# Will this change to a Trainium2 kernel pass its check?

The kernel runs 3 model parts in a row (pe, gru, lumina) on the 8 cores of one Trainium2 chip. It is written with Tile and Bass and kept as a source tree under src/, which a build step joins into one file. The check builds it, runs it in the instruction-level simulator with the race detector on, and compares the outputs with a reference. The source before the change passes.

## The change

~~~diff
--- a/src/common/banks.py
+++ b/src/common/banks.py
@@ -27,6 +27,7 @@
     ("angles", (7,), "l_in", "l_in", ()),
     ("pack", (0, 1, 2), "l_qkv", "l_qkv", ()),
     ("mean", (3, 4, 5), "l_qkv", "l_qkv", ()),
+    ("rows1_early", (3, 4), "l_qkv", "l_qkv", ("mean",)),
     ("l_v", (6, 7), "l_qkv", "l_qkv", ()),
     ("l_score", (0, 1, 2), "l_att", "l_att", ()),
     ("l_max", (3, 4, 5), "l_att", "l_att", ()),
@@ -36,7 +37,6 @@
     ("part", (0, 1, 2, 6), "l_wo", "l_wo", ()),
     ("sum", (7, 0), "l_wo", "l_wo", ("part",)),
     ("l_norm", (3, 4), "l_wo", "l_wo", ()),
-    ("rows1_early", (2, 3), "gru_out", "gru_out", ()),
     ("warm_wo2", (5,), "l_wo", "l_wo", ()),
     ("gate", (0, 2), "l_ff", "l_ff", ()),
     ("gated", (1, 6), "l_ff", "l_ff", ()),
--- a/src/gru/layer.py
+++ b/src/gru/layer.py
@@ -27,5 +27,5 @@
     steps.run(k, g, entry.spread, entry.last, between)
     tables.use(k, tables.ATTENTION)
     late = output.rows(k, g, 4, 2, banks.of("rows1_late")[0], [(k.dve, g.mul_n[5])], sb.g_y1[:, 1])
-    return g, late, lambda: output.rows(k, g, 0, 4, banks.of("rows1_early")[0], [(k.act, g.sig_z[5]), (k.act, g.sig_z[4])], sb.g_y1[:, 0])
+    return g, late, lambda: output.rows(k, g, 0, 4, banks.of("rows1_early")[0], [(k.act, k.act.n)], sb.g_y1[:, 0])
 
--- a/src/schedule.py
+++ b/src/schedule.py
@@ -23,19 +23,18 @@
     with passage(k, "project", plan.PROJECT_USE, (y0, y1)):
         ones = enter.blank(k)
         wide, narrow = mlp.rows(k, y)
-        first = early()[1]
         k.pe.after(k.dve, narrow)
         angles.make(k)
         k.x.arrived(k.pool, enter.NALL[1])
-        y1.send(k, 64, 32, sb.g_y1[0:32, 1], (k.act, late[1]))
-        y1.send(k, 0, 64, sb.g_y1[0:64, 0], (k.act, first))
         y0.send(k, 0, 128, sb.pe_y0n[:, 0], (k.act, wide))
         y0.send(k, 128, 32, sb.pe_y0n[0:32, 1], (k.dve, narrow))
         turns, v = lumina.project_heads(k, angles.mark, ones)
-        for out in (y1, y0):
-            out.arrived(k, k.sp)
+        y1.send(k, 64, 32, sb.g_y1[0:32, 1], (k.act, late[1]))
+        y1.send(k, 0, 64, sb.g_y1[0:64, 0], (k.act, early()[1]))
+        y0.arrived(k, k.sp)
+        y1.arrived(k, k.sp)
+    y0.store(k, k.outs[0], 10, 0)
     y1.store(k, k.outs[1], 6, 0)
-    y0.store(k, k.outs[0], 10, 0)
     with passage(k, "heads", plan.HEADS_USE):
         lumina.weigh_heads(k, turns, v)
     with passage(k, "middle", plan.MIDDLE_USE):
~~~

## Review

The diff moves the call of early() in src/schedule.py behind lumina.project_heads and changes its waits. What runs between the old and new places of early() in src/schedule.py?

~~~text
$ cat -n src/schedule.py | sed -n '1,60p'
1	from concourse import mybir
2	from src.common import banks, tables
3	from src.common.results import Rows
4	from src.common.sections import passage, trunk
5	from src.common.warm import warm
6	from src.gru import layer as gru
7	from src.lumina import enter, plan
8	from src.lumina import layer as lumina
9	from src.lumina import mlp as mlp_of_lumina
10	from src.pe import layer as pe
11	from src.pe import mlp
12	def run(k):
13	    with k.tc.manual_schedule(engines={mybir.EngineType.SP}):
14	        stages(k)
15	def stages(k):
16	    sb = k.sb
17	    y0, y1, y2 = Rows(k, "y0", 160, 1024), Rows(k, "y1", 96, 768), Rows(k, "y2", 32, 1536)
18	    with trunk(k, "trunk"):
19	        y, entry = pe.run(k)
20	        angles = lumina.Angles(k)
21	        g, late, early = gru.run(k, entry, [lambda: None, lambda: lumina.prefetch_late(k)])
22	        x = enter.norm_and_send(k, g, late)
23	    with passage(k, "project", plan.PROJECT_USE, (y0, y1)):
24	        ones = enter.blank(k)
25	        wide, narrow = mlp.rows(k, y)
26	        first = early()[1]
27	        k.pe.after(k.dve, narrow)
28	        angles.make(k)
29	        k.x.arrived(k.pool, enter.NALL[1])
30	        y1.send(k, 64, 32, sb.g_y1[0:32, 1], (k.act, late[1]))
31	        y1.send(k, 0, 64, sb.g_y1[0:64, 0], (k.act, first))
32	        y0.send(k, 0, 128, sb.pe_y0n[:, 0], (k.act, wide))
33	        y0.send(k, 128, 32, sb.pe_y0n[0:32, 1], (k.dve, narrow))
34	        turns, v = lumina.project_heads(k, angles.mark, ones)
35	        for out in (y1, y0):
36	            out.arrived(k, k.sp)
37	    y1.store(k, k.outs[1], 6, 0)
38	    y0.store(k, k.outs[0], 10, 0)
39	    with passage(k, "heads", plan.HEADS_USE):
40	        lumina.weigh_heads(k, turns, v)
41	    with passage(k, "middle", plan.MIDDLE_USE):
42	        x2 = lumina.middle(k, x)
43	        warm(k, banks.of("warm_wo2"), 12)
44	        tables.use(k, tables.SILU)
45	    with passage(k, "tail", plan.TAIL_USE, (y2,)):
46	        mlp_of_lumina.run(k, x2, lambda cols, ready: y2.send(k, 0, 32, sb.l_yn[:, cols], ready, cols=cols))
47	        k.x.departed(k.pool, k.x.sent)
48	        y2.arrived(k, k.sp)
49	    y2.store(k, k.outs[2], 2, 0)
~~~

The lines showed that mlp.rows, early(), angles.make and project_heads share the passage "project", opened with plan.PROJECT_USE, and that early comes from gru.run. The diff's "rows1_early" entry is in src/common/banks.py. Which stages and banks surround the new entry, and how does the tuple ("mean",) and the pair of stage names enter the bank check?

~~~text
$ cat -n src/common/banks.py | sed -n '1,80p'
1	from src.common.stages import STAGES
2	ROWS = (
3	    ("tile", (0, 1), "start", "qkv", ()),
4	    ("q", (2,), "start", "qkv", ()),
5	    ("k", (3,), "start", "qkv", ()),
6	    ("pair", (4, 5), "start", "qkv", ()),
7	    ("v", (6,), "start", "qkv", ()),
8	    ("spare", (7,), "start", "qkv", ()),
9	    ("max", (0, 1, 2, 3), "qkv", "att", ("tile", "q", "k")),
10	    ("score", (4, 5), "att", "att", ()),
11	    ("out", (6, 7), "att", "att", ()),
12	    ("own", (2, 3), "wo", "wo", ()),
13	    ("wo", (0, 1, 2, 3), "wo", "wo", ("own",)),
14	    ("norm", (4, 5), "wo", "wo", ()),
15	    ("mod", (7,), "wo", "up", ()),
16	    ("warm_wo", (6,), "wo", "wo", ()),
17	    ("up", (0, 1, 2, 3, 6, 7, 4, 5), "up", "up", ("mod",)),
18	    ("down", (0, 1, 2, 3), "down", "down", ()),
19	    ("rows0", (4, 7), "gru_out", "gru_out", ()),
20	    ("gate_a", (0, 1), "gru", "gru", ()),
21	    ("gate_b", (2, 3), "gru", "gru", ()),
22	    ("state", (5, 6), "down", "gru", ()),
23	    ("warm_gru", (7,), "gru", "gru", ()),
24	    ("rows1_late", (0, 1), "gru_out", "gru_out", ()),
25	    ("turn_x", (5,), "gru_out", "l_in", ()),
26	    ("turn_n", (6, 0), "gru_out", "l_in", ("rows1_late",)),
27	    ("angles", (7,), "l_in", "l_in", ()),
28	    ("pack", (0, 1, 2), "l_qkv", "l_qkv", ()),
29	    ("mean", (3, 4, 5), "l_qkv", "l_qkv", ()),
30	    ("l_v", (6, 7), "l_qkv", "l_qkv", ()),
31	    ("l_score", (0, 1, 2), "l_att", "l_att", ()),
32	    ("l_max", (3, 4, 5), "l_att", "l_att", ()),
33	    ("l_out", (3, 4, 5), "l_att", "l_att", ("l_max",)),
34	    ("l_row", (6, 7), "l_att", "l_att", ()),
35	    ("warm_att", (7,), "l_att", "l_att", ("l_row",)),
36	    ("part", (0, 1, 2, 6), "l_wo", "l_wo", ()),
37	    ("sum", (7, 0), "l_wo", "l_wo", ("part",)),
38	    ("l_norm", (3, 4), "l_wo", "l_wo", ()),
39	    ("rows1_early", (2, 3), "gru_out", "gru_out", ()),
40	    ("warm_wo2", (5,), "l_wo", "l_wo", ()),
41	    ("gate", (0, 2), "l_ff", "l_ff", ()),
42	    ("gated", (1, 6), "l_ff", "l_ff", ()),
43	    ("part2", (3, 4, 5, 7), "l_down", "l_down", ()),
44	    ("sum2", (0, 6), "l_down", "l_down", ()),
45	    ("rows2", (1, 2), "l_down", "l_down", ()),
46	)
47	def checked(rows):
48	    stage, table = STAGES.index, {}
49	    for i, (name, banks, first, last, _) in enumerate(rows):
50	        for other, others, a, b, _ in rows[:i]:
51	            meet = stage(first) <= stage(b) and stage(a) <= stage(last) and set(banks) & set(others)
52	            assert not meet or other in rows[i][4], (other, name)
53	        table[name] = banks
54	    return table
55	TABLE = checked(ROWS)
56	def of(name):
57	    banks = TABLE[name]
58	    return banks[0] if len(banks) == 1 else banks
~~~

The same lines left open what early() runs; the diff names output.rows in src/gru/layer.py. Where are output.rows, passage and project_heads defined?

~~~text
$ grep -rnE 'rows1_early|def rows|def passage|def project_heads|def send|def arrived|def store|g_y1|"mean"|PROJECT_USE|def after|import output|import.* norm|norm\.' src
src/pe/first.py:2:from src.pe import attention, norm, project
src/pe/first.py:15:    n, p, marks = norm.Norm(), project.Chunks(), {}
src/pe/first.py:21:            norm.stats(k, n, t, loads.x[t])
src/pe/first.py:22:            norm.rows(k, n, t)
src/pe/first.py:24:            norm.scale(k, n, t - 1)
src/pe/first.py:27:            norm.turn(k, n, t - 2, banks.of("tile"), project.BANK_SPARE, IDLE.get(t, 0))
src/pe/norm.py:16:def rows(k, s, t):
src/pe/output.py:1:from src.common import banks, norm, vectors
src/pe/output.py:45:    return norm.feature_norm(
src/pe/mlp.py:49:def rows(k, y):
src/gru/output.py:3:def rows(k, g, first, steps, bank, free, out):
src/gru/layer.py:29:    late = output.rows(k, g, 4, 2, banks.of("rows1_late")[0], [(k.dve, g.mul_n[5])], sb.g_y1[:, 1])
src/gru/layer.py:30:    return g, late, lambda: output.rows(k, g, 0, 4, banks.of("rows1_early")[0], [(k.act, g.sig_z[5]), (k.act, g.sig_z[4])], sb.g_y1[:, 0])
src/gru/plan.py:22:    ("g_y1", A0 + 30464, (P, 2, 768), BF, "gru", "l_wo"),
src/schedule.py:23:    with passage(k, "project", plan.PROJECT_USE, (y0, y1)):
src/schedule.py:30:        y1.send(k, 64, 32, sb.g_y1[0:32, 1], (k.act, late[1]))
src/schedule.py:31:        y1.send(k, 0, 64, sb.g_y1[0:64, 0], (k.act, first))
src/common/sections.py:5:def passage(k, name, uses, rows=()):
src/common/banks.py:29:    ("mean", (3, 4, 5), "l_qkv", "l_qkv", ()),
src/common/banks.py:39:    ("rows1_early", (2, 3), "gru_out", "gru_out", ()),
src/common/lines.py:15:    def after(self, line, value):
src/common/results.py:8:    def send(self, k, at, n, src, *ready, cols=slice(None)):
src/common/results.py:14:    def arrived(self, k, line):
src/common/results.py:19:    def store(self, k, out, blocks, first):
src/common/vectors.py:32:def rows_of(ap):
src/common/exchange.py:6:    def send(self, key, dst, src, behind=None, **pattern):
src/common/exchange.py:18:    def arrived(self, line, key):
src/lumina/reduce.py:11:def send(k, key, spreads, behind):
src/lumina/output.py:1:from src.common import banks, norm
src/lumina/output.py:38:    norm.short_norm(
src/lumina/layer.py:14:def project_heads(k, angles, ones):
src/lumina/project.py:1:from src.common import banks, norm, rope, vectors
src/lumina/project.py:4:BANKS, BANKS_MEAN, BANKS_V = banks.of("pack"), banks.of("mean"), banks.of("l_v")
src/lumina/project.py:29:    m = norm.root(k, BANKS_MEAN[i], TOKENS, mean, 1, sb.k_eps[:, 1:2], sb.l_ln[:, i], sb.l_rs[:, i])
src/lumina/plan.py:61:PROJECT_USE = (
src/lumina/plan.py:62:    "k_mats", "k_eps", "v_cols", "pe_y0", "pe_y0n", "g_w_o", "g_hC", "g_b_o", "g_y1", "l_angn", "l_angx", "l_cosT", "l_sinT", "l_mod", "l_g1",
src/lumina/mod.py:31:def send(k, mark, past):
src/lumina/enter.py:1:from src.common import banks, consts, norm, rope
src/lumina/enter.py:19:    y = sb.g_y1[0:32, 1]
src/lumina/enter.py:68:        marks.append((line, norm.affine(k, line, dst, sb.l_nall[:, :, c % XC], sb.l_g1[:, c : c + 1], mod.vector(k, SHIFT_A, c))))
(41 lines in all)
~~~

The banks file has "mean" on banks 3, 4 and 5 at l_qkv, and the new exemption lets rows1_early share 3 and 4. Line 3 of src/gru/output.py defines output.rows with arguments bank and free, as the grep printed. Which banks does it write, and what do its matmuls wait for?

~~~text
$ cat -n src/gru/output.py | sed -n '1,40p'
1	from src.common.names import P
2	from src.gru.config import FIRST_BLOCK, KC, SEQ
3	def rows(k, g, first, steps, bank, free, out):
4	    nc, sb = k.nc, k.sb
5	    n, x0 = steps * SEQ, SEQ * (FIRST_BLOCK + first)
6	    ps = sb.bank(bank, 2)[0:n]
7	    for line, mark in free:
8	        k.pe.after(line, mark)
9	    k.pe.after(k.dve, g.compact[first + steps - 1])
10	    for i in range(8):
11	        k.stream.wait(k.pe, f"g_w_o{i}")
12	    marks = []
13	    for at, width in ((0, 512), (512, 256)):
14	        cols = slice(at, at + width)
15	        for c in range(KC):
16	            lhs = sb.g_hC[:, c, first : first + steps].rearrange("p s b -> p (s b)")
17	            nc.tensor.matmul(ps[:, cols], lhsT=lhs, rhs=sb.g_w_o[:, c, cols], start=(c == 0), stop=False)
18	        for c in range(at // P, (at + width) // P):
19	            nc.tensor.matmul(ps[:, c * P : (c + 1) * P], lhsT=sb.pe_y0[:, c, x0 : x0 + n], rhs=sb.k_ident[:, :], start=False, stop=False)
20	        inst = nc.tensor.matmul(ps[:, cols], lhsT=sb.k_ones[0:1, 0:n], rhs=sb.g_b_o[:, cols], start=False, stop=True)
21	        k.act.after(k.pe, k.pe.mark(inst))
22	        marks.append(k.act.mark(nc.scalar.copy(out[0:n, cols], ps[:, cols])))
23	    return marks
~~~

The grep placed the use of banks.of("mean") at line 4 of src/lumina/project.py, with norm.root on BANKS_MEAN[i] at line 29. In what order, and on which engines, are the mean banks written there?

~~~text
$ cat -n src/lumina/project.py | sed -n '1,70p'
1	from src.common import banks, norm, rope, vectors
2	from src.common.names import ACT, ALU, P
3	from src.lumina.config import KC, ORDER, TILES, TOKENS
4	BANKS, BANKS_MEAN, BANKS_V = banks.of("pack"), banks.of("mean"), banks.of("l_v")
5	LOADS = (("l_qkv0",), ("l_qkv1",), ("l_qkv2", "l_qkv3"))
6	def packs(sb):
7	    low, high = slice(0, 64), slice(64, 128)
8	    return (
9	        ("lumina_gq", [(low, sb.l_qa[0:64, 0]), (high, sb.l_qa[0:64, 1])]),
10	        ("lumina_gk", [(low, sb.l_ka[0:64, 0]), (high, sb.l_ka[0:64, 1])]),
11	        ("lumina_gqk", [(low, sb.l_qa[0:64, 2]), (high, sb.l_ka[0:64, 2])]),
12	    )
13	def product(k, i, h):
14	    nc, sb = k.nc, k.sb
15	    ps = sb.bank(BANKS[i])[:, 0:TOKENS]
16	    for key in LOADS[i]:
17	        k.stream.wait(k.pe, key)
18	    for j, c in enumerate(ORDER):
19	        k.pe.after(*h[j])
20	        inst = nc.tensor.matmul(ps, lhsT=sb.l_w_qkv[:, c, i * P : (i + 1) * P], rhs=sb.l_hT[:, c], start=(j == 0), stop=(j == KC - 1))
21	    raw = k.pe.mark(inst)
22	    k.act.after(k.pe, raw)
23	    return raw, k.act.mark(nc.scalar.activation(out=sb.l_sq[:, i], in_=ps, func=ACT.Square))
24	def head_norm(k, i, raw, square, gain):
25	    nc, sb = k.nc, k.sb
26	    ms = sb.bank(BANKS_MEAN[i])[:, 0:TOKENS]
27	    k.pe.after(k.act, square)
28	    mean = k.pe.mark(nc.tensor.matmul(ms, lhsT=sb.k_head[:, :], rhs=sb.l_sq[:, i], start=True, stop=True))
29	    m = norm.root(k, BANKS_MEAN[i], TOKENS, mean, 1, sb.k_eps[:, 1:2], sb.l_ln[:, i], sb.l_rs[:, i])
30	    k.dve.after(k.pe, raw)
31	    k.dve.after(k.act, m)
32	    return k.dve.mark(nc.vector.scalar_tensor_tensor(out=sb.l_qg[:, i], in0=sb.bank(BANKS[i])[:, 0:TOKENS], scalar=vectors.col(k, gain), in1=sb.l_rs[:, i], op0=ALU.mult, op1=ALU.mult))
33	def values(k, t, h):
34	    nc, sb = k.nc, k.sb
35	    ps = sb.bank(BANKS_V[t])[:, 0:192]
36	    k.stream.wait(k.pe, "l_qkv4")
37	    for c in range(KC):
38	        inst = nc.tensor.matmul(ps, lhsT=sb.l_hT[:, c, t * P : (t + 1) * P], rhs=sb.l_w_qkv[:, c, 384:576], start=(c == 0), stop=(c == KC - 1))
39	    k.act.after(k.pe, k.pe.mark(inst))
40	    for head in range(3):
41	        at = 64 * (head % 2)
42	        inst = nc.scalar.copy(sb.l_va[:, t, head, at : at + 64], ps[:, 64 * head : 64 * head + 64])
43	    return k.act.mark(inst)
44	def run(k, h, tables, ones):
45	    sb = k.sb
46	    raws, squares, turns = {}, {}, {}
47	    plan = packs(sb)
48	    k.pe.after(k.act, tables)
49	    raws[0], squares[0] = product(k, 0, h)
50	    raws[1], squares[1] = product(k, 1, h)
51	    normed = {0: head_norm(k, 0, raws[0], squares[0], plan[0][0])}
52	    raws[2], squares[2] = product(k, 2, h)
53	    normed[1] = head_norm(k, 1, raws[1], squares[1], plan[1][0])
54	    k.act.after(k.dve, ones)
55	    values(k, 0, h)
56	    normed[2] = head_norm(k, 2, raws[2], squares[2], plan[2][0])
57	    for i in range(3):
58	        if i == 1:
59	            v = values(k, 1, h)
60	        k.dve.after(k.act, tables)
61	        turns[i] = rope.rotate(k, sb.l_qg[:, i], (k.dve, normed[i]), TOKENS, sb.l_cosT[:, :], sb.l_sinT[:, :], BANKS[i], (k.dve, normed[i]), sb.l_t1[:, i], sb.l_t2[:, i], plan[i][1])
62	    return turns, v
~~~

The grep put passage at line 5 of src/common/sections.py, and the diff moves early() behind lumina.project_heads in that passage. What does passage do with the uses and the rows on entry and on exit?

~~~text
$ cat -n src/common/sections.py | sed -n '1,40p'
1	from contextlib import contextmanager
2	def trunk(k, name):
3	    return k.tc.tile_critical(name=name)
4	@contextmanager
5	def passage(k, name, uses, rows=()):
6	    fin = k.tc.alloc_semaphore(f"fin_{name}")
7	    lines = (k.pe, k.act, k.dve, k.pool)
8	    done = {(fin, len(lines)): k.sb.whole(uses)}
9	    done |= {(r.got, 1): [r.buf[:, :, :]] for r in rows}
10	    with k.tc.tile_critical(name=name, done=done):
11	        yield
12	        for line in lines:
13	            line.after(line, line.n)
14	            line.e.nop().then_inc(fin, 1)
~~~

The grep put send, arrived and store of Rows in src/common/results.py, and the diff reorders these calls for y0 and y1. Which semaphores and waits does each use?

~~~text
$ cat -n src/common/results.py | sed -n '1,40p'
1	from src.common.names import BF, CORES
2	RUN = 2048
3	class Rows:
4	    def __init__(self, k, name, rows, width):
5	        self.name, self.pieces = name, []
6	        self.buf = k.nc.dram_tensor(f"rows_{name}", [CORES, rows, width], BF)
7	        self.got = k.tc.alloc_semaphore(f"got_{name}")
8	    def send(self, k, at, n, src, *ready, cols=slice(None)):
9	        key = f"{self.name}_{at}_{cols.start or 0}"
10	        for line, mark in ready:
11	            k.pool.after(line, mark)
12	        k.x.send(key, self.buf[:, at : at + n, cols], src, repeat="R p f -> S R p f")
13	        self.pieces.append(key)
14	    def arrived(self, k, line):
15	        for key in self.pieces:
16	            k.x.arrived(line, key)
17	        line.e.clobber_nop([line.e.lower_ap(self.buf[:, :, :])])
18	        line.e.nop().then_inc(self.got, 1)
19	    def store(self, k, out, blocks, first):
20	        n = CORES * 16
21	        dst = out[first * n : (first + blocks) * n, :].rearrange("(i c b) d -> i c (b d)", c=CORES, b=16)
22	        src = self.buf[:, 16 * first : 16 * (first + blocks), :].rearrange("c (i b) d -> i c (b d)", b=16)
23	        for i in range(blocks):
24	            k.nc.sync.dma_start(out=dst[i], in_=src[i], cond=k.pid < 1, max_dma_last_dim=RUN)
~~~

The rows lines show output.rows reads g_w_o, g_hC, g_b_o and pe_y0 on PE, now after project_heads instead of before it. Hazards: those bytes may be shared with l_sq, l_qg, l_qa or other l_ tiles; banks 3 and 4 against norm.root; the sends. src/lumina/plan.py was named by the grep. At which offsets and stages do the l_ tiles lie?

~~~text
$ cat -n src/lumina/plan.py | sed -n '1,80p'
1	from src.common.names import BF, F32, P
2	from src.pe.plan import A0
3	W0 = 68608
4	V0 = 4096
5	L0, L1 = A0, A0 + 29184 + 18048
6	ROWS = (
7	    ("l_w_qkv", W0, (P, 12, 576), BF, "down", "l_qkv"),
8	    ("l_w_o", W0 + 13824, (P, 2, 1536), BF, "down", "l_wo"),
9	    ("l_w_mod0", A0 + 29184, (P, 12, 640), BF, "wo", "wo"),
10	    ("l_w_mod3", A0 + 44544, (P, 12, 128), BF, "wo", "wo"),
11	    ("l_w_mod1", 4096, (P, 12, 256), BF, "att", "wo"),
12	    ("l_w_mod2", A0 + 20736, (P, 12, 128), BF, "wo", "wo"),
13	    ("l_w_gate", W0 + 47616, (P, 12, 512), BF, "gru", "l_ff"),
14	    ("l_w_up", W0 + 59904, (P, 12, 512), BF, "gru", "l_ff"),
15	    ("l_w_down", W0 + 72192, (P, 4, 1536), BF, "gru", "l_down"),
16	    ("l_silu", 3264, (P, 12), BF, "start", "wo"),
17	    ("l_modown", 3296, (P, 9), F32, "start", "gru"),
18	    ("l_mod", 3360, (P, 8, 9), F32, "start", "end"),
19	    ("l_g1", 3648, (P, 12), F32, "start", "end"),
20	    ("l_g2", 3712, (P, 12), F32, "start", "end"),
21	    ("l_th", 3776, (P, 12), F32, "start", "gru"),
22	    ("l_c0", 3872, (P, 12), F32, "start", "gru"),
23	    ("l_n", L0, (P, 768), BF, "l_in", "l_in"),
24	    ("l_nT", L0 + 1536, (P, 6, 32), BF, "l_in", "l_in"),
25	    ("l_nall", L0 + 7680, (P, 8, 6, 32), BF, "up", "l_in"),
26	    ("l_xT", L1, (P, 6, 32), BF, "l_in", "l_wo"),
27	    ("l_angx", W0 + 84480, (P, 8, 2, 32, 2), BF, "gru", "l_in"),
28	    ("l_angn", W0 + 86528, (P, 2, 2, 32), BF, "gru", "l_in"),
29	    ("l_cosT", W0 + 86784, (P, 256), BF, "gru", "l_qkv"),
30	    ("l_sinT", W0 + 87296, (P, 256), BF, "gru", "l_qkv"),
31	    ("l_recv", V0, (P, 8, 384), BF, "l_in", "l_down"),
32	    ("l_h2all", V0 + 6144, (P, 8, 12, 32), BF, "l_in", "l_ff"),
33	    ("l_hT", V0 + 12288, (P, 12, 256), BF, "l_in", "l_qkv"),
34	    ("l_sq", V0 + 18432, (P, 3, 256), BF, "l_qkv", "l_qkv"),
35	    ("l_rs", V0 + 19968, (P, 3, 256), F32, "l_qkv", "l_qkv"),
36	    ("l_ln", V0 + 23040, (P, 3, 256), F32, "l_qkv", "l_qkv"),
37	    ("l_qg", V0 + 26112, (P, 3, 256), BF, "l_qkv", "l_qkv"),
38	    ("l_t1", V0 + 27648, (P, 3, 256), BF, "l_qkv", "l_qkv"),
39	    ("l_t2", V0 + 29184, (P, 3, 256), BF, "l_qkv", "l_qkv"),
40	    ("l_qa", V0 + 30720, (P, 3, 256), BF, "l_in", "l_att"),
41	    ("l_ka", V0 + 32256, (P, 3, 256), BF, "l_in", "l_att"),
42	    ("l_va", V0 + 33792, (P, 2, 3, 128), BF, "l_in", "l_att"),
43	    ("l_PT", V0 + 35328, (P, 3, 2, 256), BF, "l_att", "l_att"),
44	    ("l_lnr", V0 + 38400, (P, 2, 256), F32, "l_att", "l_att"),
45	    ("l_rl", V0 + 40448, (P, 2, 256), F32, "l_att", "l_att"),
46	    ("l_m2", V0 + 42496, (P, 6), BF, "l_att", "l_att"),
47	    ("l_mix", V0 + 42528, (P, 2, 256), BF, "l_att", "l_wo"),
48	    ("l_send", V0 + 43552, (P, 8, 12, 32), BF, "l_wo", "l_down"),
49	    ("l_x2", V0 + 18432, (P, 12, 32), F32, "l_wo", "l_down"),
50	    ("l_x2b", V0 + 19968, (P, 12, 32), BF, "l_wo", "l_wo"),
51	    ("l_c", V0 + 20736, (P, 12, 32), F32, "l_wo", "l_wo"),
52	    ("l_sq2", V0 + 22272, (P, 12, 32), BF, "l_wo", "l_wo"),
53	    ("l_rstd", V0 + 23040, (P, 2, 32), F32, "l_wo", "l_wo"),
54	    ("l_h2", V0 + 23296, (P, 12, 32), BF, "l_wo", "l_wo"),
55	    ("l_hid", V0 + 24064, (P, 4, 256), BF, "l_ff", "l_down"),
56	    ("l_sg", V0 + 26112, (P, 2, 256), F32, "l_ff", "l_ff"),
57	    ("l_c2", V0 + 28160, (P, 12, 32), F32, "l_down", "l_down"),
58	    ("l_y", V0 + 29696, (P, 12, 32), BF, "l_down", "end"),
59	    ("l_yn", V0 + 30464, (32, 1536), BF, "l_down", "end"),
60	)
61	PROJECT_USE = (
62	    "k_mats", "k_eps", "v_cols", "pe_y0", "pe_y0n", "g_w_o", "g_hC", "g_b_o", "g_y1", "l_angn", "l_angx", "l_cosT", "l_sinT", "l_mod", "l_g1",
63	    "l_g2", "l_nall", "l_hT", "l_w_qkv", "l_sq", "l_ln", "l_rs", "l_qg", "l_t1", "l_t2", "l_qa", "l_ka", "l_va",
64	)
65	HEADS_USE = ("k_mats", "k_minus", "l_qa", "l_ka", "l_va", "l_m2", "l_PT", "l_lnr", "l_rl", "l_mix", "l_w_o", "l_send", "l_recv")
66	MIDDLE_USE = ("k_mats", "k_eps", "l_mod", "l_g2", "l_recv", "l_x2", "l_xT", "l_x2b", "l_c", "l_sq2", "l_rstd", "l_h2", "l_h2all")
67	TAIL_USE = (
68	    "k_mats", "l_mod", "l_recv", "l_x2", "l_h2all", "l_w_gate", "l_w_up", "l_w_down", "l_sg", "l_hid", "l_send", "l_c2", "l_y", "l_yn",
69	)
~~~

Line 22 of src/gru/plan.py, as the grep printed it, gives g_y1 an offset A0 + 30464 and the stages gru to l_wo. The reads of g_w_o, g_hC and g_b_o by output.rows move behind the writes of project.run. At which offsets and until which stages do those tiles lie?

~~~text
$ cat -n src/gru/plan.py | sed -n '1,50p'
1	from src.common.names import BF, F32, P
2	from src.pe.plan import A0
3	W0 = 4096
4	G0 = A0 + 29184 + 10240
5	ROWS = (
6	    ("g_w_in", W0, (P, 6, 2304), BF, "down", "gru"),
7	    ("g_w_back", W0 + 27648, (P, 6, 2304), BF, "down", "gru"),
8	    ("g_w_o", W0 + 55296, (P, 6, 768), BF, "down", "l_wo"),
9	    ("g_h", G0, (P, 2, 192), F32, "down", "gru"),
10	    ("g_hb", G0 + 1536, (P, 192), BF, "down", "gru"),
11	    ("g_hT", G0 + 1920, (P, 6, 7, 32), BF, "down", "gru_out"),
12	    ("g_xT", G0 + 4608, (P, 6, 6, 32), BF, "down", "gru_out"),
13	    ("g_b_in", G0 + 6912, (1, 2304), BF, "down", "gru"),
14	    ("g_b_o", G0 + 11520, (1, 768), BF, "down", "l_wo"),
15	    ("g_r", A0 + 25856, (P, 192), F32, "gru", "gru"),
16	    ("g_z", A0 + 26624, (P, 192), F32, "gru", "gru"),
17	    ("g_xn", A0 + 34688, (P, 2, 192), F32, "gru", "gru"),
18	    ("g_u", A0 + 28160, (P, 192), F32, "gru", "gru"),
19	    ("g_t", A0 + 28928, (P, 192), F32, "gru", "gru"),
20	    ("g_n", A0 + 29696, (P, 192), F32, "gru", "gru"),
21	    ("g_hC", A0 + 33536, (P, 6, 6, 16), BF, "gru", "l_wo"),
22	    ("g_y1", A0 + 30464, (P, 2, 768), BF, "gru", "l_wo"),
23	)
~~~

The plans keep g_w_o (59392 to 68608), g_hC, g_b_o and g_y1 until l_wo, and V0 + 43552 + 6144 = 53792 ends l_send below g_w_o, so those bytes likely stay apart; pe_y0 is open. Line 29 of src/lumina/project.py calls norm.root on the mean banks. Which engine reads those banks there, and does it leave a mark?

~~~text
$ cat -n src/common/norm.py | sed -n '1,40p'
1	from src.common.names import ACT, ALU, P
2	def affine(k, line, out, x, scale, shift):
3	    if line is k.act:
4	        return line.mark(k.nc.scalar.activation(out=out, in_=x, func=ACT.Identity, scale=scale, bias=shift))
5	    return line.mark(k.nc.vector.tensor_scalar(out=out, in0=x, scalar1=scale, scalar2=shift, op0=ALU.mult, op1=ALU.add))
6	def sums(k, parts, bank, n):
7	    ps = k.sb.bank(bank)[:, 0:n]
8	    for i, (part, line, mark) in enumerate(parts):
9	        k.pe.after(line, mark)
10	        inst = k.nc.tensor.matmul(ps, lhsT=k.sb.k_ones[:, :], rhs=part, start=(i == 0), stop=(i == len(parts) - 1))
11	    return k.pe.mark(inst)
12	def root(k, bank, n, mark, width, eps, ln, rstd):
13	    nc = k.nc
14	    k.act.after(k.pe, mark)
15	    m = k.act.mark(nc.scalar.activation(out=ln, in_=k.sb.bank(bank)[:, 0:n], func=ACT.Ln, scale=1.0 / width, bias=eps))
16	    k.act.after(k.act, m)
17	    m = k.act.mark(nc.scalar.activation(out=rstd, in_=ln, func=ACT.Exp, scale=-0.5))
18	    return m
19	def feature_norm(k, x, x_mark, parts, c, sq, ln, rstd, chunks, n, width, eps, banks, out, gain, bias, idle=None):
20	    nc, sb = k.nc, k.sb
21	    total = sums(k, parts, banks[0], n)
22	    mean = sb.bank(banks[0])[:, 0:n].unsqueeze(1).broadcast_to([P, chunks, n])
23	    k.dve.after(k.pe, total)
24	    k.dve.after(k.dve, x_mark)
25	    half, squares, centred = chunks // 2, [], {}
26	    for a, b in ((0, half), (half, chunks)):
27	        centred[a] = k.dve.mark(
28	            nc.vector.scalar_tensor_tensor(out=c[:, a:b], in0=mean[:, a:b], scalar=-1.0 / width, in1=x[:, a:b], op0=ALU.mult, op1=ALU.add)
29	        )
30	    if idle:
31	        idle(0)
32	    for a, b in ((0, half), (half, chunks)):
33	        k.act.after(k.dve, centred[a])
34	        m = k.act.mark(nc.scalar.activation(out=sq[:, a:b], in_=c[:, a:b], func=ACT.Square))
35	        squares += [(sq[:, i], k.act, m) for i in range(a, b)]
36	    total = sums(k, squares, banks[1], n)
37	    if idle:
38	        idle(1)
39	    m = root(k, banks[1], n, total, width, eps, ln, rstd)
40	    k.dve.after(k.act, m)
~~~

Line 12 of src/common/results.py hands each piece to k.x.send and line 16 waits by key through k.x.arrived; the change sends y0 before y1. The grep placed both in src/common/exchange.py. Is there a semaphore for each key or one shared count, and does the order of sends on the queue enter a wait?

~~~text
$ cat -n src/common/exchange.py | sed -n '1,50p'
1	class Exchange:
2	    def __init__(self, tc, nc):
3	        self.tc, self.nc = tc, nc
4	        self.left, self.sent = tc.alloc_semaphore("exchange_left"), 0
5	        self.came = {}
6	    def send(self, key, dst, src, behind=None, **pattern):
7	        if behind:
8	            self.arrived(*behind)
9	        sem = self.tc.alloc_semaphore(f"came_{key}")
10	        self.nc.gpsimd.remote_dma_broadcast_einops(dst, src, sem, self.left, **pattern)
11	        self.sent += self.nc.gpsimd.remote_dma_broadcast_local_sem_inc
12	        self.came[key] = (sem, 16)
13	        return self.sent
14	    def gather(self, key, dst, src, behind=None):
15	        return self.send(key, dst, src, behind, repeat="R p f -> S p R f")
16	    def scatter(self, key, dst, src, behind=None):
17	        return self.send(key, dst, src, behind, rearrange="R p S f -> S p R f")
18	    def arrived(self, line, key):
19	        sem, value = self.came[key]
20	        if line.seen.get(key, 0) < value:
21	            line.e.wait_ge(sem, value)
22	            line.seen[key] = value
23	    def departed(self, line, sent):
24	        if line.seen.get("left", 0) < sent:
25	            line.e.wait_ge(self.left, sent)
26	            line.seen["left"] = sent
~~~

Line 15 of src/common/norm.py reads the mean bank on ACT and marks that read, so k.act.n covers it; src/common/exchange.py gives each key its own semaphore. Open are the bytes of pe_y0, how after waits, other waits on departed, and l_max or l_score on banks 3 and 4 next. Which lines settle these?

~~~text
$ grep -rnE '"pe_y0n?", |^A0|^A0 =|A0, |departed\(|self\.n\b|\.wait_ge|def mark|def after|seen\.get|"l_max"|"l_score"|BANKS?_MAX|BANKS?_SCORE|def weigh_heads|def project_heads|project\.run|early\(' src
src/pe/layer.py:21:    vectors.load_early(k, loads.early)
src/pe/layer.py:40:    warm(k, attention.BANKS_SCORE[1], 12)
src/pe/layer.py:60:        k.x.departed(line, k.x.sent)
src/pe/layer.py:62:    lumina_layer.prefetch_early(k)
src/pe/plan.py:12:    ("pe_hT", A0, (P, 8, 1280), BF, "start", "qkv"),
src/pe/plan.py:27:    ("pe_PT0", A0, (P, 10, 512), BF, "att", "att"),
src/pe/plan.py:36:    ("pe_x2", A0, (P, 8, 160), F32, "wo", "down"),
src/pe/plan.py:43:    ("pe_y0", A0 + 19200, (P, 8, 160), BF, "down", "l_in"),
src/pe/plan.py:44:    ("pe_y0n", A0 + 21760, (P, 2, 1024), BF, "down", "l_qkv"),
src/pe/attention.py:5:BANKS_MAX, BANKS_SCORE, BANKS_OUT = banks.of("max")[::2], banks.of("score"), banks.of("out")
src/pe/attention.py:11:        self.max_ring, self.score_ring = softmax.Pass(BANKS_MAX), softmax.Pass(BANKS_SCORE)
src/schedule.py:26:        first = early()[1]
src/schedule.py:47:        k.x.departed(k.pool, k.x.sent)
src/common/banks.py:31:    ("l_score", (0, 1, 2), "l_att", "l_att", ()),
src/common/banks.py:32:    ("l_max", (3, 4, 5), "l_att", "l_att", ()),
src/common/banks.py:33:    ("l_out", (3, 4, 5), "l_att", "l_att", ("l_max",)),
src/common/lines.py:5:        self.n = 0
src/common/lines.py:7:    def mark(self, inst):
src/common/lines.py:9:        self.n += 1
src/common/lines.py:10:        return self.n
src/common/lines.py:15:    def after(self, line, value):
src/common/lines.py:16:        if value and self.seen.get(line.name, 0) < value:
src/common/lines.py:17:            self.e.wait_ge(line.sem, value)
src/common/lines.py:21:        self.name, self.sem, self.n = name, tc.alloc_semaphore(f"batch_{name}"), 0
src/common/lines.py:24:        self.n += 16
src/common/lines.py:27:        if line.seen.get(self.name, 0) < self.n:
src/common/lines.py:28:            line.e.wait_ge(self.sem, self.n)
src/common/lines.py:29:            line.seen[self.name] = self.n
src/common/stream.py:11:            self.sp.e.wait_ge(self.sems[lane], 16 * (i // LANES))
src/common/stream.py:21:        if line.seen.get(name, 0) < value:
src/common/stream.py:22:            line.e.wait_ge(self.sems[lane], value)
src/common/vectors.py:35:def load_early(k, batch):
src/common/exchange.py:20:        if line.seen.get(key, 0) < value:
src/common/exchange.py:21:            line.e.wait_ge(sem, value)
src/common/exchange.py:23:    def departed(self, line, sent):
src/common/exchange.py:24:        if line.seen.get("left", 0) < sent:
src/common/exchange.py:25:            line.e.wait_ge(self.left, sent)
src/lumina/reduce.py:9:    k.x.departed(line, k.send_free)
src/lumina/layer.py:2:def prefetch_early(k):
src/lumina/layer.py:14:def project_heads(k, angles, ones):
(47 lines in all)
~~~

The grep gave pe_y0 at A0 + 19200 until l_in, one count per engine in src/common/lines.py, and departed in src/lumina/reduce.py:9; it did not show lumina's users of l_score and l_max. Open: whether PE in "heads" waits for fin_project before it rewrites banks 3 and 4. Does the changed kernel pass the check?

## Verdict

1. The change moves early() behind project_heads, from banks 2 and 3 to 3 and 4, with k.act.n as its wait; y1's last sends move too. 2. Banks, inside: project.py:26-29 writes the mean banks on PE; norm.py:14-17 reads them on ACT and marks. early() runs after these, so k.act.n includes those marks; output.py:8 makes PE wait for it. Before, head_norm waited for squares (project.py:27) that followed early's copies on ACT. 3. Banks, after: l_max has banks 3, 4 and 5 at l_att. The ACT copies (output.py:22) now come last, so turns and v no longer follow them. sections.py:12-14 makes ACT wait for its own last mark before it raises fin, which covers l_qa and l_ka. That "heads" waits for fin before PE writes is likely but was not read: this weighs most and stays open. 4. Bytes: lumina/plan.py:34-39 puts the tiles new at l_qkv at 22528 to 34816. g_w_o starts at 59392; g_w_o, g_hC, g_b_o and g_y1 live until l_wo. pe_y0 ends at l_in by plan, but it shares stage down with g_w_in and g_w_back, which together span 4096 to 59392, so it likely lies outside. 5. Sends: exchange.py:9 allocates a semaphore per key, and Rows has its own got, so order changes no arrival count. The value send_free behind reduce.py:9 was not read; likely unaffected. 6. SP waits for both arrivals before both stores; no cycle was seen. The kernel likely passes.

Forecast: passes.

## The check

~~~text
tile_stack_pe_gru_lumina.py: 46 modules, 1837 lines
Relative error of output 0 in the simulator: 2.944e-03
Relative error of output 1 in the simulator: 3.911e-03
Relative error of output 2 in the simulator: 4.373e-03
1 passed
~~~

## What the pass rests on

The changed kernel passes; the result does not show which wait keeps banks 3 and 4 safe. src/lumina/project.py:61 hands (k.dve, normed[i]) to rope.rotate, which may already place PE behind norm.root without k.act.n. Where do rope.rotate and the readers of turns stand in src/?

~~~text
$ grep -rnE 'def rotate|banks\.of\("l_|weigh_heads|send_free|turns|fin_' src
src/main.py:19:        self.up_done, self.send_free = {}, 0
src/pe/layer.py:36:    k.sp.after(k.dve, projected.turns[2, 0].done)
src/pe/project.py:31:        self.raw, self.turns, self.values = {}, {}, {}
src/pe/project.py:55:        before = s.turns.get((i - 1, which))
src/pe/project.py:66:    before = s.turns.get((i - 1, which))
src/pe/project.py:67:    s.turns[i, which] = rope.rotate(
src/pe/attention.py:69:    k.pe.after(k.dve, p.turns[1, 0].done)
src/pe/attention.py:77:    k.pe.after(k.dve, p.turns[2, 1].done)
src/pe/attention.py:85:    k.pe.after(k.dve, p.turns[1, 0].sin)
src/schedule.py:31:        turns, v = lumina.project_heads(k, angles.mark, ones)
src/schedule.py:39:        lumina.weigh_heads(k, turns, v)
src/common/sections.py:6:    fin = k.tc.alloc_semaphore(f"fin_{name}")
src/common/rope.py:27:def rotate(k, raw, raw_mark, n, cos, sin, bank, bank_free, t1, t2, outs):
src/build.py:117:            outer += [x for x in (*(y.annotation for y in args), getattr(n, "returns", None)) if x]
src/lumina/reduce.py:9:    k.x.departed(line, k.send_free)
src/lumina/layer.py:16:def weigh_heads(k, turns, v):
src/lumina/layer.py:17:    output.partials(k, attention.run(k, turns, v))
src/lumina/mlp.py:29:    k.send_free = k.x.sent
src/lumina/project.py:4:BANKS, BANKS_MEAN, BANKS_V = banks.of("pack"), banks.of("mean"), banks.of("l_v")
src/lumina/project.py:46:    raws, squares, turns = {}, {}, {}
src/lumina/project.py:61:        turns[i] = rope.rotate(k, sb.l_qg[:, i], (k.dve, normed[i]), TOKENS, sb.l_cosT[:, :], sb.l_sinT[:, :], BANKS[i], (k.dve, normed[i]), sb.l_t1[:, i], sb.l_t2[:, i], plan[i][1])
src/lumina/project.py:62:    return turns, v
src/lumina/attention.py:6:def run(k, turns, v):
src/lumina/attention.py:9:    k.pe.after(k.dve, turns[2].done)
~~~

The diff's early() follows lumina.project_heads, whose last PE work is rope.rotate, imported from src.common at line 1 of src/lumina/project.py. Which engines run the rotation, and does its matmul wait for the DVE mark that follows norm.root, so that PE is behind ACT's bank reads anyway?

~~~text
$ cat -n src/common/rope.py | sed -n '1,50p'
1	from src.common.names import ALU, P
2	class Tables:
3	    def __init__(self, wide, bank):
4	        self.wide, self.bank, self.turned, self.copied = wide, bank, 0, 0
5	    def add(self, k, jobs):
6	        nc, sb = k.nc, k.sb
7	        k.pool.after(k.pe, self.turned)
8	        for i, (angles, _) in enumerate(jobs):
9	            n = angles.shape[1]
10	            for h in range(2):
11	                src = angles.unsqueeze(3).broadcast_to([P, n, 32, 2])
12	                spread = k.pool.mark(nc.gpsimd.tensor_copy(self.wide[:, 4 * i : 4 * i + n, h], src))
13	        k.pe.after(k.pool, spread)
14	        k.pe.after(k.act, self.copied)
15	        ps = sb.bank_bf(self.bank)
16	        for i, (angles, _) in enumerate(jobs):
17	            for t in range(angles.shape[1]):
18	                src = self.wide[:, 4 * i + t].rearrange("p h i two -> p (h i two)")
19	                inst = nc.tensor.transpose(ps[:, (4 * i + t) * P : (4 * i + t + 1) * P], src, sb.k_ident[:, :])
20	        self.turned = k.pe.mark(inst)
21	        k.act.after(k.pe, self.turned)
22	        for i, (angles, out) in enumerate(jobs):
23	            cols = ps[:, 4 * i * P : (4 * i + angles.shape[1]) * P]
24	            self.copied = k.act.mark(nc.scalar.copy(out, cols.rearrange("p (t c b) -> p t c b", c=8, b=16)))
25	class Turn:
26	    turned = sin = done = None
27	def rotate(k, raw, raw_mark, n, cos, sin, bank, bank_free, t1, t2, outs):
28	    nc, sb, r = k.nc, k.sb, Turn()
29	    ps = sb.bank(bank)[:, 0:n]
30	    k.pe.after(*raw_mark)
31	    k.pe.after(*bank_free)
32	    r.turned = k.pe.mark(nc.tensor.matmul(ps, lhsT=sb.k_turn[:, :], rhs=raw, start=True, stop=True))
33	    k.dve.after(*raw_mark)
34	    nc.vector.tensor_mul(t1, raw, cos)
35	    k.dve.after(k.pe, r.turned)
36	    r.sin = k.dve.chain(nc.vector.tensor_mul(t2, ps, sin))
37	    for rows, dst in outs:
38	        inst = nc.vector.tensor_tensor(out=dst, in0=t1[rows], in1=t2[rows], op=ALU.add)
39	    r.done = k.dve.mark(inst)
40	    return r
~~~

Lines 30 and 31 of src/common/rope.py make PE wait for normed[2], which follows root's ACT mark, so k.act.n at layer.py:30 looks redundant. Line 9 of src/lumina/attention.py has PE wait on turns[2].done. Which bank does PE write first, and does it wait for an ACT mark later than early()'s copies?

~~~text
$ cat -n src/lumina/attention.py | sed -n '1,55p'
1	from src.common import banks, softmax
2	from src.common.names import ACT, AXIS, P
3	from src.common.warm import warm
4	from src.lumina.config import HEADS, SCALE, TILES, TOKENS
5	BANKS_MAX, BANKS_ROW, BANKS_SCORE, BANKS_OUT, BANK_SPARE = (banks.of(n) for n in ("l_max", "l_row", "l_score", "l_out", "warm_att"))
6	def run(k, turns, v):
7	    nc, sb = k.nc, k.sb
8	    maxima, rows, probs, done = {}, {}, {}, {}
9	    k.pe.after(k.dve, turns[2].done)
10	    k.pe.after(k.act, v)
11	    for h in range(HEADS):
12	        ps = sb.bank(BANKS_MAX[h])
13	        for t in range(TILES):
14	            inst = nc.tensor.matmul(ps[:, t * TOKENS : (t + 1) * TOKENS], lhsT=sb.l_qa[:, h, t * P : (t + 1) * P], rhs=sb.l_ka[:, h], start=True, stop=True)
15	        k.dve.after(k.pe, k.pe.mark(inst))
16	        maxima[h] = k.dve.mark(nc.vector.reduce_max(out=sb.l_m2[:, 2 * h : 2 * h + 2], in_=ps.rearrange("p (t n) -> p t n", t=TILES), axis=AXIS.X))
17	    ring = softmax.Pass(BANKS_ROW)
18	    for h in range(HEADS):
19	        rows[h] = softmax.max_rows(k, sb.l_m2[:, 2 * h : 2 * h + 2], maxima[h], TILES, ring, sb.l_qa[64:65, h], k.act)
20	    for h in range(HEADS):
21	        ps = sb.bank(BANKS_SCORE[h])
22	        k.pe.after(k.act, rows[h])
23	        for t in range(TILES):
24	            inst = nc.tensor.matmul(ps[:, t * TOKENS : (t + 1) * TOKENS], lhsT=sb.l_ka[:, h, t * P : (t + 1) * P], rhs=sb.l_qa[:, h], start=True, stop=True)
25	        k.act.after(k.pe, k.pe.mark(inst))
26	        probs[h] = k.act.mark(nc.scalar.activation(out=sb.l_PT[:, h].rearrange("p t n -> p (t n)"), in_=ps, func=ACT.Exp, scale=SCALE))
27	    for h in range(HEADS):
28	        k.pe.after(k.dve, maxima[h])
29	        warm(k, BANK_SPARE, 1)
30	        for t in range(TILES):
31	            done[h] = softmax.value_unit(k, sb.bank(BANKS_OUT[h])[:, 0:TOKENS], sb.l_va[:, t, h], sb.l_PT[:, h, t], probs[h], t == 0, t == TILES - 1)
32	    warm(k, BANK_SPARE, 8)
33	    mixed = {}
34	    for group in ((0, 1), (2,)):
35	        slot = group[0] // 2
36	        for h in group:
37	            mine, sums = softmax.halves(h == 1)
38	            k.act.after(k.pe, done[h])
39	            inst = softmax.log(k, sb.l_lnr[mine, slot], sb.bank(BANKS_OUT[h])[sums, 0:TOKENS])
40	        k.act.chain(inst)
41	        rows = slice(0, 64 * len(group))
42	        k.dve.after(k.act, k.act.mark(softmax.inverse(k, sb.l_rl[rows, slot], sb.l_lnr[rows, slot])))
43	        for h in group:
44	            mine = softmax.halves(h == 1)[0]
45	            k.dve.after(k.pe, done[h])
46	            mixed[h] = k.dve.mark(nc.vector.tensor_mul(sb.l_mix[mine, h // 2], sb.bank(BANKS_OUT[h])[mine, 0:TOKENS], sb.l_rl[mine, slot]))
47	    return mixed
~~~

Lines 6 to 14 of src/common/sections.py hand (fin, 4) to tile_critical as done for the used tiles. Whether this holds back the engines of the next passage was left open. Where does lib/concourse/tile.py treat done in tile_critical?

~~~text
$ grep -rnE 'def tile_critical|done\b' lib/concourse/tile.py
(library or docs, not printed)
~~~

Lines 9 to 16 of src/lumina/attention.py put the l_max matmul on PE behind turns[2].done and v, neither later than early()'s ACT copies, so fin_project remains; the grep of lib/concourse/tile.py, lines 633 to 2281, defined no done argument there. Where do the libraries describe tile_critical and done?

~~~text
$ grep -rnE 'tile_critical\(|done: |done=|`done|entry barrier|entry waits|at entry|on entry' lib/concourse
(library or docs, not printed)
~~~

The grep named tile_critical's done argument at lines 849 to 854 of lib/concourse/tile_rust.pyi; what waits on it was not shown. Pool also waits for early()'s ACT mark before y1's send, so its share of fin_project repeats ACT's. With the ACT and Pool shares removed in "project" alone, is anything left that orders early()'s copies before the l_max matmul?

The share of ACT in fin_project, which Pool repeats because it waits for early()'s mark before y1's send, likely holds the l_max matmuls on banks 3 and 4 (src/lumina/attention.py:14) behind early()'s ACT copies from those banks (src/gru/output.py:22). The waits on turns[2].done and v at attention.py:9-10 come from work before these copies. Without both shares, PE and DVE alone raise fin_project, and PE can rewrite bank 3 or 4 while ACT still copies from it: likely a data race.

~~~diff
--- a/src/common/sections.py
+++ b/src/common/sections.py
@@ -4,7 +4,7 @@
 @contextmanager
 def passage(k, name, uses, rows=()):
     fin = k.tc.alloc_semaphore(f"fin_{name}")
-    lines = (k.pe, k.act, k.dve, k.pool)
+    lines = (k.pe, k.dve) if name == "project" else (k.pe, k.act, k.dve, k.pool)
     done = {(fin, len(lines)): k.sb.whole(uses)}
     done |= {(r.got, 1): [r.buf[:, :, :]] for r in rows}
     with k.tc.tile_critical(name=name, done=done):
~~~

The build likely succeeds and the simulator stops with a RaceCondition on PSUM between an ACT copy of early()'s rows and a PE matmul of src/lumina/attention.py:14 in bank 3 or 4.

~~~text
tile_stack_pe_gru_lumina.py: 46 modules, 1837 lines
E   concourse.bass_interp.WorkerRaceCondition: Worker process crashed during simulation: 1 (exit code 1), 2 (exit code 1), 3 (exit code 1), 4 (exit code 1), 5 (exit code 1), 6 (exit code 1), 7 (exit code 1), 8 (exit code 1)
E   Worker 1 raised bass_rust.PsumBankConflict: PSUM bank conflict (core 0): PE WRITE(psum_banks) and the earlier Activation READ(psum_banks) both use PSUM bank 3, partitions 0-31, and nothing orders them: the earlier instruction is Activation instruction #203 and engine PE is only synchronized with Activation instructions through #202. Two engines may not access one 2048-byte PSUM bank within the same 32-partition quadrant at the same time, reads included and whether or not their bytes overlap (here partitions 0-63 on Activation and 0-127 on PE): the bank is one single-ported RAM per partition and the hardware does not arbitrate. On trn2 the NEFF runs to completion and NRT reports TRAINIUM_NC_ERROR_TYPE_PSUM_COLLISION (NRT_EXEC_COMPLETED_WITH_ERR, code 1004), a colliding read can return corrupted data and a colliding Activation or DVE write is mostly dropped; measured for every pairing of a PE write, an Activation read or write and a DVE read or write in one block, clean across quadrants and across banks. Order the two with a semaphore wait, or put them on different banks. (neuron-c
E   Prior Instruction I-3657 : ACT TensorCopy wait:S[line_pe]>=298 out=[dt.bfloat16@timed_kernel/g_y1_171_set:[[1536, 64], [1, 512]]] in=[dt.float32@psum_banks_set+1536:[[4096, 64], [1, 512]]]  update:S[line_act]++1 layer=timed_kernel
E   Current Instruction I-3705 :  PE Matmult wait:S[fin_project]>=2 out=[dt.float32@psum_banks_set+1536:[[4096, 128], [1, 256]]] in=[dt.bfloat16@timed_kernel/l_ka_206_set:[[768, 128], [1, 256]], dt.bfloat16@timed_kernel/l_qa_205_set:[[768, 128], [1, 128]]] start_tensor_calc=True stop_tensor_calc=True tile_size=(128, 128) tile_position=(0, 0)  layer=timed_kernel
E   Prior READ AP: PhysicalAccessPattern(ap=[[4096, 64], [1, 512]], offset=1536, dtype=dt.float32, dynamic_ap_info=None, memref='psum_banks', memsetref='psum_banks_set', shape_register=None, bass_ap=None)
E   Current WRITE AP: PhysicalAccessPattern(ap=[[4096, 128], [1, 256]], offset=1536, dtype=dt.float32, dynamic_ap_info=None, memref='psum_banks', memsetref='psum_banks_set', shape_register=None, bass_ap=None)
E   Prior Instruction Traceback:
E     File "test_sim_stack_pe_gru_lumina.py", line 1161, in test_tile_stack_pe_gru_lumina
E       _rtest()
E     File "test_sim_stack_pe_gru_lumina.py", line 867, in test_tile_stack_pe_gru_lumina
E       _ret = tile_stack_pe_gru_lumina_kernel(tc, ins, outs)
E     File "src/main.py:35, in tile_stack_pe_gru_lumina_kernel
E       schedule__run(k)
E     File "src/schedule.py:14, in schedule__run
E       schedule__stages(k)
E     File "src/schedule.py:33, in schedule__stages
E       y1.send(k, 0, 64, sb.g_y1[0:64, 0], (k.act, early()[1]))
E     File "src/gru/layer.py:30, in <lambda>
E       return g, late, lambda: gru_output__rows(k, g, 0, 4, common_banks__of("rows1_early")[0], [(k.act, k.act.n)], sb.g_y1[:, 0])
E     File "src/gru/output.py:22, in gru_output__rows
E       marks.append(k.act.mark(nc.scalar.copy(out[0:n, cols], ps[:, cols])))
E   Current Instruction Traceback:
E     File "test_sim_stack_pe_gru_lumina.py", line 1161, in test_tile_stack_pe_gru_lumina
E       _rtest()
E     File "test_sim_stack_pe_gru_lumina.py", line 867, in test_tile_stack_pe_gru_lumina
E       _ret = tile_stack_pe_gru_lumina_kernel(tc, ins, outs)
E     File "src/main.py:35, in tile_stack_pe_gru_lumina_kernel
E       schedule__run(k)
E     File "src/schedule.py:14, in schedule__run
E       schedule__stages(k)
E     File "src/schedule.py:39, in schedule__stages
E       lumina_layer__weigh_heads(k, turns, v)
E     File "src/lumina/layer.py:17, in lumina_layer__weigh_heads
E       lumina_output__partials(k, lumina_attention__run(k, turns, v))
E     File "src/lumina/attention.py:14, in lumina_attention__run
E       inst = nc.tensor.matmul(ps[:, t * lumina_config__TOKENS : (t + 1) * lumina_config__TOKENS], lhsT=sb.l_qa[:, h, t * common_names__P : (t + 1) * common_names__P], rhs=sb.l_ka[:, h], start=True, stop=True)
E   (The other workers' errors are in this exception's `raised`, and on stderr.)
1 failed
~~~

## Why

In the changed kernel early()'s ACT copies (src/gru/output.py:22) read banks 3 and 4 after project_heads, and the l_max matmuls of the next passage (src/lumina/attention.py:14) write banks 3, 4 and 5. The marks turns[2].done and v, named at attention.py:9-10, come from project_heads, which is called before early(). ACT waits for its own last mark before it raises fin_project (src/common/sections.py:12-14). With the shares of ACT and Pool removed, the PE matmul waited for fin_project>=2, and worker 1 reported that nothing ordered it and such a copy on bank 3. That run does not separate the two shares, and no run left out k.act.n. To carry away: the kernel passed before and after the change with PE, ACT, DVE and Pool all raising fin_project, and the changed kernel failed with PE and DVE alone.

Read before the verdict: src/schedule.py:1-60, src/common/banks.py:1-80, src/gru/output.py:1-40, src/lumina/project.py:1-70, src/common/sections.py:1-40, src/common/results.py:1-40, src/lumina/plan.py:1-80, src/gru/plan.py:1-50, src/common/norm.py:1-40, src/common/exchange.py:1-50.
